# Will this change to a Trainium2 kernel pass its check?

The kernel runs 3 model parts in a row (gptneo, yuan, nllbd) on the 8 cores of one Trainium2 chip. It is written with Tile and Bass and kept as a source tree under src/, which a build step joins into one file. The check builds it, runs it in the instruction-level simulator with the race detector on, and compares the outputs with a reference. The source before the change passes.

## The change

~~~diff
--- a/src/common/layout.py
+++ b/src/common/layout.py
@@ -35,7 +35,6 @@
     **gptneo.BANKS,
     **yuan.BANKS,
     **nllbd.BANKS,
-    "warm_probs": (2, 1, "probs", "probs"),
     "warm_ln1": (4, 1, "ln1", "ln1"),
     "warm_self": (5, 1, "self", "selfproj"),
     "warm_soft": (4, 1, "selfmix", "selfmix"),
--- a/src/schedule.py
+++ b/src/schedule.py
@@ -4,6 +4,7 @@
 from src.nllbd import cross, final, memory, mlp, selfattn
 from src.nllbd import weights as nllbd_weights
 from src.yuan import keys, outproj, probs, qkv, scores, values
+from src.yuan.config import GROUPS
 def run(env):
     with env.tc.manual_schedule(), exchange.Exchange(env) as xch:
         k = consts.loads(env)
@@ -51,11 +52,20 @@
         vals.load(c)
     outproj.own_columns(env, y0)
     probs.prepare(env, k)
-    s_t = scores.run(env, q, cache)
     qkv.new_token(env, k, q)
+    p = probs.Softmax(env, k, q)
+    half = range(GROUPS // 2), range(GROUPS // 2, GROUPS)
+    scores.run(env, q, cache, p.s_t[0], 0, range(GROUPS))
+    p.load(0)
+    scores.run(env, q, cache, p.s_t[1], 1, half[0])
+    p.spread(0)
+    scores.run(env, q, cache, p.s_t[1], 1, half[1])
+    p.load(1)
+    p.operand(0)
+    p.spread(1)
+    p.operand(1)
     nllbd_weights.first(env)
     env.stream.store(env.outs[0][:, :], y0[:].rearrange("p r f -> p (r f)"))
-    p = probs.run(env, k, q, s_t)
     nllbd_weights.small(env, k)
     return vals.run(p)
 def _yuan_output(env, k, xch, mix):
--- a/src/yuan/plan.py
+++ b/src/yuan/plan.py
@@ -9,12 +9,12 @@
     "qk_rot": (142 * K, 2 * K, "rope", "keys3"),
     **{f"k_raw{i}": (152 * K + 8 * K * i, 8 * K, "load", "keys0") for i in range(3)},
     **{f"k_raw{i}": (56 * K - 8 * K * (i - 3), 8 * K, "keys0", "keys1") for i in (3, 4)},
-    **{f"k_raw{i}": (152 * K + 8 * K * (i - 5), 8 * K, "sum0", "keys3" if i == 7 else "keys2") for i in (5, 6, 7)},
+    **{f"k_raw{i}": (152 * K + 8 * K * (i - 5), 8 * K, "sum0", "keys2") for i in (5, 6, 7)},
     **{f"k_t{i}": (64 * K + 8 * K * i, 8 * K, "keys0" if i < 5 else "keys1" if i < 7 else "rope", "keys3") for i in range(8)},
-    "s_t": (112 * K, 1 * K, "probs", "probs"),
-    "p": (113 * K, 1 * K, "probs", "probs"),
-    "spread": (148 * K, 4 * K, "rope", "probs"),
-    "p_blk": (118 * K, 4 * K, "probs", "values"),
+    **{f"s_t{h}": (158 * K + 512 * h, 512, "keys3", "probs") for h in range(2)},
+    "p": (170 * K, 1 * K, "keys3", "probs"),
+    **{f"spread{h}": (148 * K + 2 * K * h, 2 * K, "keys2", "probs") for h in range(2)},
+    "p_blk": (171 * K, 4 * K, "keys3", "values"),
     **{f"v_raw{i}": (8 * K * i, 8 * K, "qkv", "values") for i in range(8)},
     **{f"w_o_{i}": (128 * K + 4 * K * i, 4 * K, "keys2", "crossout") for i in range(2)},
     "mix_t": (125 * K + 512, 512, "values", "crossout"),
@@ -26,7 +26,7 @@
     "v_new": (206 * K + 544, 1 * K, "qkv", "probs"),
     "q_bf": (144 * K, 512, "rope", "keys3"),
     "q_t": (204 * K + 544, 512, "qkv", "keys3"),
-    "pv_new": (122 * K, 512, "probs", "values"),
+    "pv_new": (175 * K, 512, "keys3", "values"),
     "dot_junk": (144 * K + 512, 512, "rope", "keys3"),
     "place": (201 * K + 768, 32, "load", "probs"),
     "trig": (202 * K + 384, 512, "load", "rope"),
@@ -34,14 +34,16 @@
 }
 BANKS = {
     "trig_t": (3, 1, "load", "load"),
-    **{f"k_t{i}": (4 + i, 1, "keys0", "keys3") for i in range(4)},
+    **{f"k_t{i}": (4 + i, 1, "keys0", "keys2") for i in range(4)},
     "h_t0": (0, 1, "qkv", "qkv"),
     "h_t1": (1, 1, "qkv", "qkv"),
     "qk": (2, 1, "qkv", "rope"),
-    "v": (3, 1, "qkv", "keys3"),
+    "v": (3, 1, "qkv", "keys2"),
     "q_t": (0, 1, "rope", "rope"),
-    "s_t": (0, 1, "keys2", "probs"),
-    "s": (1, 1, "probs", "probs"),
+    "s_t0": (0, 1, "keys3", "probs"),
+    "s_t1": (1, 1, "keys3", "probs"),
+    "s0": (2, 1, "keys3", "probs"),
+    "s1": (3, 1, "keys3", "probs"),
     **{f"p_t{i}": ((4, 5, 6, 7)[i], 1, "probs", "probs") for i in range(4)},
     "mix": (3, 1, "values", "part"),
     "yo0": (4, 1, "part", "part"),
--- a/src/yuan/probs.py
+++ b/src/yuan/probs.py
@@ -3,70 +3,59 @@
 from src.common.pipe import Step
 from src.common.softmax import exp_row, minus_max
 from src.common.turn import copy
-from src.common.warm import warm
 from src.yuan.config import GROUPS, HEADS, SEQS, SUB, U
-class Probs:
-    pass
 def prepare(env, k):
     nc = env.nc
-    k.spread = env.sbuf("spread", [P, HEADS, U, SEQS, HEADS, SUB])
-    nc.gpsimd.memset(k.spread[:].rearrange("p k u a h s -> p (k u a h s)"), 0.0)
+    k.spread = [env.sbuf(f"spread{h}", [P, U, SEQS, HEADS, SUB]) for h in range(HEADS)]
+    for t in k.spread:
+        nc.gpsimd.memset(t[:].rearrange("p u a h s -> p (u a h s)"), 0.0)
     k.place = env.sbuf("place", [P, SEQS], F32)
     nc.vector.tensor_reduce(
         out=k.place[:], in_=k.ident_f[:].rearrange("p (i a) -> p a i", a=SEQS), axis=AXIS.X, op=ALU.add
     )
-def run(env, k, q, s_t):
-    nc, stat = env.nc, k.stat
-    turned = env.sbuf("s_t", [P, HEADS, P], F32)
-    nc.vector.tensor_copy(out=turned[:], in_=s_t[:])
-    s = env.psum("s", [P, HEADS, P])
-    for head in range(HEADS):
-        nc.tensor.transpose(s[:, head, :], turned[:, head, :], k.ident_f[:])
-    warm(env, k, "warm_probs", 8)
-    shift, total, new, inv = stat[:, 34:36], stat[:, 36:38], stat[:, 38:40], stat[:, 40:42]
-    minus_max(env, shift, s[:], q.s_new_minus)
-    p = env.sbuf("p", [P, HEADS, P], F32)
-    for head in range(HEADS):
-        exp_row(env, p[:, head, :], s[:, head, :], shift[:, head : head + 1], total[:, head : head + 1])
-    nc.vector.tensor_tensor(out=new, in0=shift, in1=q.s_new_minus, op=ALU.subtract)
-    nc.scalar.activation(out=new, in_=new, func=ACT.Exp)
-    nc.vector.tensor_tensor(out=total, in0=total, in1=new, op=ALU.add)
-    nc.vector.reciprocal(out=inv, in_=total)
-    placed = stat[:, 42:50].rearrange("p (h a) -> p h a", h=HEADS)
-    nc.vector.tensor_tensor(
-        out=placed, in0=k.place[:].unsqueeze(1).to_broadcast([P, HEADS, SEQS]),
-        in1=inv.unsqueeze(2).to_broadcast([P, HEADS, SEQS]), op=ALU.mult,
-    )
-    rows = [p[:, head, :].rearrange("p (u s) -> p u s", u=U) for head in range(HEADS)]
-    nc.vector.tensor_tensor(
-        out=k.spread[:, 0, :, :, 0, :], in0=rows[0].unsqueeze(2).to_broadcast([P, U, SEQS, SUB]),
-        in1=placed[:, 0, :].unsqueeze(1).unsqueeze(3).to_broadcast([P, U, SEQS, SUB]), op=ALU.mult,
-    )
-    for a in range(SEQS):
-        nc.scalar.activation(
-            out=k.spread[:, 1, :, a, 1, :], in_=rows[1], func=ACT.Copy, scale=placed[:, 1, a : a + 1]
+class Softmax:
+    def __init__(self, env, k, q):
+        self.env, self.k, self.q = env, k, q
+        self.s_t = [env.psum(f"s_t{h}", [P, P]) for h in range(HEADS)]
+        self.turned = [env.sbuf(f"s_t{h}", [P, P], F32) for h in range(HEADS)]
+        self.p = env.sbuf("p", [P, HEADS, P], F32)
+        self.blk = env.sbuf("p_blk", [P, U, GROUPS, SEQS * HEADS])
+        self.pv = env.sbuf("pv_new", [P, HEADS, P])
+        self.inv = k.stat[:, 40:42]
+    def load(self, h):
+        self.env.nc.vector.tensor_copy(out=self.turned[h][:], in_=self.s_t[h][:])
+    def spread(self, h):
+        nc, stat = self.env.nc, self.k.stat
+        s = self.env.psum(f"s{h}", [P, P])
+        nc.tensor.transpose(s[:], self.turned[h][:], self.k.ident_f[:])
+        shift, total, new = (stat[:, at + h : at + h + 1] for at in (34, 36, 38))
+        minus, inv = self.q.s_new_minus[:, h : h + 1], self.inv[:, h : h + 1]
+        minus_max(self.env, shift, s[:], minus)
+        exp_row(self.env, self.p[:, h, :], s[:], shift, total)
+        nc.vector.tensor_tensor(out=new, in0=shift, in1=minus, op=ALU.subtract)
+        nc.scalar.activation(out=new, in_=new, func=ACT.Exp)
+        nc.vector.tensor_tensor(out=total, in0=total, in1=new, op=ALU.add)
+        nc.vector.reciprocal(out=inv, in_=total)
+        placed = stat[:, 42 + SEQS * h : 42 + SEQS * (h + 1)]
+        nc.vector.tensor_scalar(out=placed, in0=self.k.place[:], scalar1=inv, scalar2=None, op0=ALU.mult)
+        rows = self.p[:, h, :].rearrange("p (u s) -> p u s", u=U)
+        nc.vector.tensor_tensor(
+            out=self.k.spread[h][:, :, :, h, :], in0=rows.unsqueeze(2).to_broadcast([P, U, SEQS, SUB]),
+            in1=placed.unsqueeze(1).unsqueeze(3).to_broadcast([P, U, SEQS, SUB]), op=ALU.mult,
         )
-    nc.vector.tensor_tensor(out=new, in0=new, in1=inv, op=ALU.mult)
-    out = Probs()
-    out.pv = env.sbuf("pv_new", [P, HEADS, P])
-    for head in range(HEADS):
-        nc.scalar.activation(
-            out=out.pv[:, head, :], in_=q.v[:, head, :], func=ACT.Copy, scale=new[:, head : head + 1]
-        )
-    out.blk = env.sbuf("p_blk", [P, U, GROUPS, SEQS * HEADS])
-    _turn(env, k, out.blk)
-    return out
-def _turn(env, k, blk):
-    banks = [env.psum(f"p_t{b}", [P, 2, HEADS, P]) for b in range(U // 2)]
-    def fill(b):
-        for u in range(2):
-            for head in range(HEADS):
-                rows = k.spread[:, head, 2 * b + u, :, :, :].rearrange("p a h s -> p (a h s)")
-                last = env.nc.tensor.matmul(banks[b][:, u, head, :], rows, k.ident[:], start=True, stop=True)
-        return last
-    def empty(b):
-        out = blk[:, 2 * b : 2 * b + 2, :, :].rearrange("p u i (a h) -> p u (i a) h", h=HEADS)
-        return copy(env, b, out, banks[b][:].rearrange("p u h b -> p u b h"))
-    steps = [Step(banks[b], partial(fill, b), b % 2, partial(empty, b), b, blk) for b in range(U // 2)]
-    env.pipe.run("probs", steps, [k.spread, k.ident])
+        nc.vector.tensor_tensor(out=new, in0=new, in1=inv, op=ALU.mult)
+        nc.scalar.activation(out=self.pv[:, h, :], in_=self.q.v[:, h, :], func=ACT.Copy, scale=new)
+    def operand(self, h):
+        half = U // 2
+        banks = [self.env.psum(f"p_t{2 * h + b}", [P, half, P]) for b in range(2)]
+        out = self.blk[:].rearrange("p u i (a h) -> p u (i a) h", h=HEADS)
+        def fill(b):
+            for u in range(half):
+                rows = self.k.spread[h][:, half * b + u, :, :, :].rearrange("p a h s -> p (a h s)")
+                last = self.env.nc.tensor.matmul(banks[b][:, u, :], rows, self.k.ident[:], start=True, stop=True)
+            return last
+        def empty(b):
+            return copy(self.env, b, out[:, half * b : half * (b + 1), :, h], banks[b][:])
+        steps = [Step(banks[b], partial(fill, b), b, partial(empty, b), b, self.blk) for b in range(2)]
+        self.env.pipe.run("probs", steps, [self.k.spread[h], self.k.ident])
 
--- a/src/yuan/scores.py
+++ b/src/yuan/scores.py
@@ -1,16 +1,14 @@
-from src.common.env import P
-from src.yuan.config import CHUNK, G, GROUPS, HEADS, SEQS
-def run(env, q, keys):
-    s_t = env.psum("s_t", [P, HEADS, P])
+from src.yuan.config import CHUNK, HEADS, SEQS
+def run(env, q, keys, s_t, head, groups):
     def body():
-        for i in range(GROUPS):
-            for g in range(G):
-                b, head = SEQS * i + g // HEADS, g % HEADS
+        for i in groups:
+            for a in range(SEQS):
+                b = SEQS * i + a
                 last = env.nc.tensor.matmul(
-                    s_t[:, head, b : b + 1], keys.k_t[i // CHUNK][:, i % CHUNK, g, :], q.q_t[:, head, b : b + 1],
+                    s_t[:, b : b + 1], keys.k_t[i // CHUNK][:, i % CHUNK, a * HEADS + head, :], q.q_t[:, head, b : b + 1],
                     start=True, stop=True,
                 )
         return last
-    env.pipe.thin("scores", body, [*keys.k_t, q.q_t, s_t])
-    return s_t
+    chunks = sorted({i // CHUNK for i in groups})
+    env.pipe.thin("scores", body, [*(keys.k_t[c] for c in chunks), q.q_t, s_t])
 
~~~

## Review

The diff moves the score and softmax tiles of src/yuan/plan.py to new offsets, banks and phases and splits the softmax by head. Which files make up src/, so that the placement, pipe and phase code can be found?

~~~text
$ wc -l src/*
    1 src/NAME
  206 src/build.py
   27 src/common/arena.py
    6 src/common/combine.py
   79 src/common/consts.py
   27 src/common/env.py
   38 src/common/exchange.py
   50 src/common/layout.py
   40 src/common/norm.py
   40 src/common/pipe.py
    8 src/common/softmax.py
   31 src/common/stream.py
   33 src/common/turn.py
    9 src/common/warm.py
   10 src/gptneo/combine.py
   10 src/gptneo/config.py
   22 src/gptneo/down.py
   25 src/gptneo/plan.py
   27 src/gptneo/prologue.py
   26 src/gptneo/up.py
   10 src/main.py
   74 src/nllbd/attend.py
   13 src/nllbd/config.py
   23 src/nllbd/cross.py
    9 src/nllbd/final.py
   15 src/nllbd/fold.py
   37 src/nllbd/memory.py
   57 src/nllbd/mlp.py
   78 src/nllbd/plan.py
   44 src/nllbd/selfattn.py
   43 src/nllbd/weights.py
  103 src/schedule.py
   18 src/yuan/config.py
   39 src/yuan/keys.py
   51 src/yuan/outproj.py
   53 src/yuan/plan.py
   71 src/yuan/probs.py
   69 src/yuan/qkv.py
   15 src/yuan/scores.py
   32 src/yuan/values.py
 1569 total
~~~

Which offsets, sizes, first phases and last phases does src/yuan/plan.py give to each tile and bank before the change?

~~~text
$ cat -n src/yuan/plan.py | sed -n '1,60p'
1	K = 1024
2	BUFFERS = {
3	    **{f"w_{n}": (128 * K + 8 * K * i, 8 * K, "load", "qkv") for i, n in enumerate("qkv")},
4	    "y0_t": (120 * K, 4 * K, "qkv", "qkv"),
5	    "sq_junk": (124 * K, 4 * K, "qkv", "qkv"),
6	    "qk_s": (136 * K, 2 * K, "rope", "keys3"),
7	    "qk_cos": (138 * K, 2 * K, "rope", "keys3"),
8	    "qk_sin": (140 * K, 2 * K, "rope", "keys3"),
9	    "qk_rot": (142 * K, 2 * K, "rope", "keys3"),
10	    **{f"k_raw{i}": (152 * K + 8 * K * i, 8 * K, "load", "keys0") for i in range(3)},
11	    **{f"k_raw{i}": (56 * K - 8 * K * (i - 3), 8 * K, "keys0", "keys1") for i in (3, 4)},
12	    **{f"k_raw{i}": (152 * K + 8 * K * (i - 5), 8 * K, "sum0", "keys3" if i == 7 else "keys2") for i in (5, 6, 7)},
13	    **{f"k_t{i}": (64 * K + 8 * K * i, 8 * K, "keys0" if i < 5 else "keys1" if i < 7 else "rope", "keys3") for i in range(8)},
14	    "s_t": (112 * K, 1 * K, "probs", "probs"),
15	    "p": (113 * K, 1 * K, "probs", "probs"),
16	    "spread": (148 * K, 4 * K, "rope", "probs"),
17	    "p_blk": (118 * K, 4 * K, "probs", "values"),
18	    **{f"v_raw{i}": (8 * K * i, 8 * K, "qkv", "values") for i in range(8)},
19	    **{f"w_o_{i}": (128 * K + 4 * K * i, 4 * K, "keys2", "crossout") for i in range(2)},
20	    "mix_t": (125 * K + 512, 512, "values", "crossout"),
21	    "yo_part0": (32 * K, 2 * K, "part", "sum1"),
22	    "yo_part1": (34 * K, 2 * K, "crossfold", "final"),
23	    "y0_own": (203 * K, 512, "qkv", "final"),
24	    "y1_blk0": (204 * K, 288, "sum1", "sum1"),
25	    "y1_blk1": (204 * K + 288, 256, "sum1", "final"),
26	    "v_new": (206 * K + 544, 1 * K, "qkv", "probs"),
27	    "q_bf": (144 * K, 512, "rope", "keys3"),
28	    "q_t": (204 * K + 544, 512, "qkv", "keys3"),
29	    "pv_new": (122 * K, 512, "probs", "values"),
30	    "dot_junk": (144 * K + 512, 512, "rope", "keys3"),
31	    "place": (201 * K + 768, 32, "load", "probs"),
32	    "trig": (202 * K + 384, 512, "load", "rope"),
33	    "trig_b": (123 * K, 256, "load", "load"),
34	}
35	BANKS = {
36	    "trig_t": (3, 1, "load", "load"),
37	    **{f"k_t{i}": (4 + i, 1, "keys0", "keys3") for i in range(4)},
38	    "h_t0": (0, 1, "qkv", "qkv"),
39	    "h_t1": (1, 1, "qkv", "qkv"),
40	    "qk": (2, 1, "qkv", "rope"),
41	    "v": (3, 1, "qkv", "keys3"),
42	    "q_t": (0, 1, "rope", "rope"),
43	    "s_t": (0, 1, "keys2", "probs"),
44	    "s": (1, 1, "probs", "probs"),
45	    **{f"p_t{i}": ((4, 5, 6, 7)[i], 1, "probs", "probs") for i in range(4)},
46	    "mix": (3, 1, "values", "part"),
47	    "yo0": (4, 1, "part", "part"),
48	    "yo1": (5, 1, "part", "part"),
49	    "yo2": (0, 1, "crossfold", "crossfold"),
50	    "yo3": (1, 1, "crossfold", "crossfold"),
51	    "y1": (3, 1, "sum1", "sum1"),
52	    "y1b": (3, 1, "crossout", "crossout"),
53	}
~~~

src/yuan/plan.py places v in bank 3 until keys3 and k_raw7 at offset 152 K + 16 K until keys3; the change ends both at keys2. What does src/common/layout.py, a file of 50 lines, list as phase names and other buffers?

~~~text
$ grep -rnE '.*' src/common/layout.py
1:from src.gptneo import plan as gptneo
2:from src.nllbd import plan as nllbd
3:from src.yuan import plan as yuan
4:K = 1024
5:STAGES = (
6:    "load", "norm", "up", "down", "keys0", "sum0", "keys1", "qkv", "rope", "keys2", "keys3", "probs", "values", "part", "memory", "sum1",
7:    "ln1", "self", "selfproj", "selfmix", "crossfold", "ln2", "cross", "crossmix", "crossout", "ln3", "mlp", "mlpout", "final",
8:)
9:BUFFERS = {
10:    **gptneo.BUFFERS,
11:    **yuan.BUFFERS,
12:    **nllbd.BUFFERS,
13:    "rx_gptneo_parts": (176 * K, 4 * K, "load", "final"),
14:    "rx_gptneo_y": (180 * K, 4 * K, "load", "final"),
15:    "rx_yuan_parts0": (184 * K, 2 * K, "load", "final"),
16:    "rx_yuan_y0": (186 * K, 2 * K + 192, "load", "final"),
17:    "rx_yuan_parts1": (188 * K + 256, 2 * K, "load", "final"),
18:    "rx_yuan_y1": (190 * K + 256, 2 * K, "load", "final"),
19:    "rx_nllbd_self": (192 * K + 256, 2 * K, "load", "final"),
20:    "rx_nllbd_cross": (194 * K + 256, 2 * K, "load", "final"),
21:    "rx_nllbd_parts": (196 * K + 256, 2 * K, "load", "final"),
22:    "rx_nllbd_y": (198 * K + 256, 2 * K, "load", "final"),
23:    "zeros": (205 * K + 544, 1 * K, "load", "final"),
24:    "stat": (205 * K + 32, 256, "load", "final"),
25:    "ident": (200 * K + 256, 256, "load", "final"),
26:    "ident_f": (200 * K + 512, 512, "load", "final"),
27:    "ident_8": (205 * K + 288, 256, "load", "final"),
28:    "ones": (201 * K, 256, "load", "final"),
29:    "ones_8": (201 * K + 256, 256, "load", "final"),
30:    "causal": (201 * K + 512, 256, "load", "final"),
31:    "gains": (202 * K, 192, "load", "final"),
32:    "gains_b": (122 * K + 768, 96, "load", "load"),
33:}
34:BANKS = {
35:    **gptneo.BANKS,
36:    **yuan.BANKS,
37:    **nllbd.BANKS,
38:    "warm_probs": (2, 1, "probs", "probs"),
39:    "warm_ln1": (4, 1, "ln1", "ln1"),
40:    "warm_self": (5, 1, "self", "selfproj"),
(50 lines in all)
~~~

The listing gave src/schedule.py 103 lines. Where do keys, qkv, scores and probs stand in it before the change?

~~~text
$ cat -n src/schedule.py | sed -n '1,80p'
1	from src.common import consts, exchange
2	from src.common.warm import prepare, warm
3	from src.gptneo import combine, down, prologue, up
4	from src.nllbd import cross, final, memory, mlp, selfattn
5	from src.nllbd import weights as nllbd_weights
6	from src.yuan import keys, outproj, probs, qkv, scores, values
7	def run(env):
8	    with env.tc.manual_schedule(), exchange.Exchange(env) as xch:
9	        k = consts.loads(env)
10	        cache, vals = keys.Keys(env, k), values.Values(env, k)
11	        y0 = _gptneo(env, k, xch, cache)
12	        mix = _yuan_attention(env, k, y0, cache, vals)
13	        y1, stats, mem = _yuan_output(env, k, xch, mix)
14	        _nllbd(env, k, xch, mix, y1, stats, mem)
15	def _gptneo(env, k, xch, cache):
16	    prologue.loads(env)
17	    for c in range(3):
18	        cache.load(c)
19	    qkv.loads(env)
20	    consts.own_columns(env, k)
21	    consts.build(env, k)
22	    prepare(env, k)
23	    h = prologue.norm(env, k)
24	    k.vecs1.finish(k)
25	    consts.trig(env, k)
26	    hid = up.run(env, k, h)
27	    part = down.run(env, hid)
28	    for c in (3, 4):
29	        cache.load(c)
30	    parts = combine.send(env, xch, part)
31	    for c in range(3):
32	        cache.turn(c)
33	    for c in (5, 6, 7):
34	        cache.load(c)
35	    return combine.total(env, k, xch, parts)
36	def _yuan_attention(env, k, y0, cache, vals):
37	    for c in (3, 4):
38	        cache.turn(c)
39	    for c in range(6):
40	        vals.load(c)
41	    for c in (5, 6):
42	        cache.turn(c)
43	    q = qkv.project(env, k, y0)
44	    qkv.scale(env, k, q)
45	    qkv.turn(env, k, q)
46	    cache.turn(7)
47	    qkv.operand(env, k, q)
48	    nllbd_weights.memory(env)
49	    outproj.load(env, 0)
50	    for c in (6, 7):
51	        vals.load(c)
52	    outproj.own_columns(env, y0)
53	    probs.prepare(env, k)
54	    s_t = scores.run(env, q, cache)
55	    qkv.new_token(env, k, q)
56	    nllbd_weights.first(env)
57	    env.stream.store(env.outs[0][:, :], y0[:].rearrange("p r f -> p (r f)"))
58	    p = probs.run(env, k, q, s_t)
59	    nllbd_weights.small(env, k)
60	    return vals.run(p)
61	def _yuan_output(env, k, xch, mix):
62	    part = outproj.partial_sums(env, mix, 0)
63	    sent = outproj.send(xch, part, 0)
64	    k.gains3.finish()
65	    selfattn.fold_weights(env, k)
66	    k.vecs3.finish(k)
67	    mem = memory.turn(env, k)
68	    y1, stats = outproj.total(env, k, xch, sent, 0)
69	    selfattn.fold_biases(env, k)
70	    memory.keys_values(env, k, mem)
71	    warm(env, k, "warm_ln1", 5)
72	    return y1, stats, mem
73	def _nllbd(env, k, xch, mix, y1, stats, mem):
74	    store_half = lambda half, y: env.stream.store(
75	        env.outs[1][:, half * 1024 : (half + 1) * 1024].rearrange("p (r f) -> p r f", f=128), y
76	    )
77	    nllbd_weights.second(env, xch.rx["yuan_y0"])
78	    h = selfattn.norm(env, k, y1, stats)
79	    memory.store(env, k, mem)
80	    res, heads = selfattn.run(env, k, xch, y1, h)
~~~

The listing gave src/common/arena.py 27 lines. How does it turn the phase ranges of the plan into live tiles, and does it check for overlaps of bytes or banks?

~~~text
$ cat -n src/common/arena.py | sed -n '1,27p'
1	from src.common.layout import BANKS, BUFFERS, STAGES
2	BANK = 2048
3	SIZE = {"float32": 4, "bfloat16": 2}
4	def check():
5	    order = {s: i for i, s in enumerate(STAGES)}
6	    rows = [("sbuf", n, *r) for n, r in BUFFERS.items()] + [("psum", n, *r) for n, r in BANKS.items()]
7	    for i, (kind, name, at, size, first, last) in enumerate(rows):
8	        assert order[first] <= order[last], name
9	        for kind2, name2, at2, size2, first2, last2 in rows[:i]:
10	            bytes_meet = kind == kind2 and at < at2 + size2 and at2 < at + size
11	            lives_meet = order[first] <= order[last2] and order[first2] <= order[last]
12	            assert not (bytes_meet and lives_meet), f"{name} and {name2} share {kind} bytes while both live"
13	class Arena:
14	    def __init__(self, tc, stack):
15	        check()
16	        self._sbuf = stack.enter_context(tc.sbuf_pool(name="arena", bufs=1))
17	        self._psum = stack.enter_context(tc.psum_pool(name="banks", bufs=1))
18	    def sbuf(self, name, shape, dtype):
19	        at, size = BUFFERS[name][:2]
20	        need = SIZE[dtype.name] if hasattr(dtype, "name") else 4
21	        for n in shape[1:]:
22	            need *= n
23	        assert need <= size, f"{name} needs {need} bytes, the plan has {size}"
24	        return self._sbuf.tile(list(shape), dtype, name=name, tag=name, offset=at)
25	    def psum(self, name, shape, dtype):
26	        bank = BANKS[name][0]
27	        return self._psum.tile(list(shape), dtype, name=name, tag=name, offset=bank * BANK)
~~~

The listing gave src/common/pipe.py 40 lines. What do pipe.run and pipe.thin put on which engines, and how do they wait and signal for the tiles in their lists?

~~~text
$ cat -n src/common/pipe.py | sed -n '1,40p'
1	ENGINES = ("dve", "act")
2	SETS = 2
3	class Step:
4	    def __init__(self, bank, fill, turn, empty, ready, out):
5	        self.bank, self.fill, self.turn, self.empty, self.ready, self.out = bank, fill, turn, empty, ready, out
6	class Pipe:
7	    def __init__(self, tc):
8	        self.tc, self.nc, self.runs, self.thin_runs = tc, tc.nc, 0, 0
9	        self.sets = [{e: tc.alloc_semaphore(f"pipe_{e}{i}") for e in ("pe", *ENGINES)} for i in range(SETS)]
10	        self.thin_sem = tc.alloc_semaphore("thin")
11	    def run(self, name, steps, reads, empty_reads=()):
12	        nc, sem = self.nc, self.sets[self.runs % SETS]
13	        self.runs += 1
14	        with self.tc.tile_critical(name=f"{name}_{self.runs}", done=self._done(sem, steps, reads, empty_reads)):
15	            for step in steps:
16	                step.fill().then_inc(sem["pe"], 1)
17	            seen = {0: -1, 1: -1}
18	            for step in steps:
19	                if step.ready > seen[step.turn]:
20	                    (nc.scalar if step.turn else nc.vector).wait_ge(sem["pe"], step.ready + 1)
21	                    seen[step.turn] = step.ready
22	                step.empty().then_inc(sem[ENGINES[step.turn]], 1)
23	    def thin(self, name, body, tiles):
24	        self.thin_runs += 1
25	        with self.tc.tile_critical(name=f"{name}_thin{self.thin_runs}", done={(self.thin_sem, 1): [t[:] for t in tiles]}):
26	            body().then_inc(self.thin_sem, 1)
27	    @staticmethod
28	    def _done(sem, steps, reads, empty_reads):
29	        done = {(sem["pe"], len(steps)): [t[:] for t in reads]}
30	        last, count = {}, {0: 0, 1: 0}
31	        for step in steps:
32	            count[step.turn] += 1
33	            for tile in (step.bank, step.out):
34	                last[id(tile), step.turn] = tile, count[step.turn]
35	        for turn, n in count.items():
36	            for tile in empty_reads if n else ():
37	                last[id(tile), turn] = tile, n
38	        for (_, turn), (tile, n) in last.items():
39	            done.setdefault((sem[ENGINES[turn]], n), []).append(tile[:])
40	        return done
~~~

The listing gave src/yuan/qkv.py 69 lines. Where are v, s_new_minus and v_new written and read, and which tile does q.v name?

~~~text
$ cat -n src/yuan/qkv.py | sed -n '1,69p'
1	from src.common.env import ACT, ALU, BF16, F32, P
2	from src.common.norm import rms_scale
3	from src.common.stream import SHORT
4	from src.common.turn import turn_columns
5	from src.yuan.config import D, EPS, HEADS, KT, SCALE
6	class Query:
7	    pass
8	def loads(env):
9	    env.w_qkv = []
10	    for n in "qkv":
11	        w = env.sbuf("w_" + n, [P, KT, 256])
12	        env.stream.load(w, env.ins["yuan_w_" + n][:, :].rearrange("(p j) n -> p j n", p=P), longest=SHORT)
13	        env.w_qkv.append(w)
14	def project(env, k, y0):
15	    nc = env.nc
16	    flat = y0[:].rearrange("p r f -> p (r f)")
17	    junk = env.sbuf("sq_junk", [P, D])
18	    h = env.sbuf("y0_t", [P, KT, P])
19	    turn_columns(env, k, h, flat, ("h_t0", "h_t1"), k.gains["yuan_g_a"])
20	    rstd, rstd_q = rms_scale(env, k.stat, junk[:], flat, D, EPS, SCALE)
21	    qk, v = env.psum("qk", [P, 512]), env.psum("v", [P, 256])
22	    for j in range(KT):
23	        for acc, w in zip((qk[:, 0:256], qk[:, 256:512], v[:]), env.w_qkv):
24	            first = j == 0 and w is not env.w_qkv[1]
25	            nc.tensor.matmul(acc, h[:, j, :], w[:, j, :], start=first, stop=j == KT - 1, skip_group_check=True)
26	    out = Query()
27	    out.qk, out.v_acc, out.rstd, out.rstd_q = qk, v, rstd, rstd_q
28	    return out
29	def scale(env, k, out):
30	    out.s = env.sbuf("qk_s", [P, 4, 2, 64], F32)
31	    flat = out.s[:].rearrange("p h c e -> p (h c e)")
32	    for at, rstd in ((0, out.rstd_q), (256, out.rstd)):
33	        env.nc.scalar.activation(out=flat[:, at : at + 256], in_=out.qk[:, at : at + 256], func=ACT.Copy, scale=rstd)
34	def turn(env, k, out):
35	    nc = env.nc
36	    cos, sin = env.sbuf("qk_cos", [P, 4, 2, 64], F32), env.sbuf("qk_sin", [P, 4, 2, 64], F32)
37	    for i, t in enumerate((cos, sin)):
38	        trig = k.trig[:, i, :].unsqueeze(1).to_broadcast([P, 8, 64])
39	        nc.vector.tensor_tensor(
40	            out=t[:].rearrange("p h c e -> p (h c) e"), in0=out.s[:].rearrange("p h c e -> p (h c) e"), in1=trig,
41	            op=ALU.mult,
42	        )
43	    out.rot = env.sbuf("qk_rot", [P, 4, P], F32)
44	    nc.vector.tensor_tensor(out=out.rot[:, :, 0:64], in0=cos[:, :, 0, :], in1=sin[:, :, 1, :], op=ALU.subtract)
45	    nc.vector.tensor_tensor(out=out.rot[:, :, 64:128], in0=cos[:, :, 1, :], in1=sin[:, :, 0, :], op=ALU.add)
46	    out.q = env.sbuf("q_bf", [P, HEADS, P])
47	    nc.vector.tensor_copy(out=out.q[:], in_=out.rot[:, 0:2, :])
48	def operand(env, k, out):
49	    nc = env.nc
50	    turned = env.psum("q_t", [P, HEADS, P], BF16)
51	    for head in range(HEADS):
52	        nc.tensor.transpose(turned[:, head, :], out.q[:, head, :], k.ident[:])
53	    out.q_t = env.sbuf("q_t", [P, HEADS, P])
54	    nc.vector.tensor_copy(out=out.q_t[:], in_=turned[:])
55	def new_token(env, k, out):
56	    nc = env.nc
57	    out.v = env.sbuf("v_new", [P, HEADS, P], F32)
58	    nc.vector.tensor_scalar(
59	        out=out.v[:].rearrange("p h e -> p (h e)"), in0=out.v_acc[:], scalar1=out.rstd, scalar2=None, op0=ALU.mult
60	    )
61	    s_new = k.stat[:, 32:34]
62	    dots = env.sbuf("dot_junk", [P, P], F32)
63	    for head in range(HEADS):
64	        nc.vector.tensor_tensor_reduce(
65	            out=dots[:], in0=out.rot[:, head, :], in1=out.rot[:, 2 + head, :], scale=1.0, scalar=0.0, op0=ALU.mult,
66	            op1=ALU.add, accum_out=s_new[:, head : head + 1],
67	        )
68	    out.s_new_minus = k.stat[:, 56:58]
69	    nc.vector.tensor_scalar(out=out.s_new_minus, in0=s_new, scalar1=-1.0, scalar2=None, op0=ALU.mult)
~~~

The listing gave src/yuan/keys.py 39 lines. Which engines write k_t and read k_raw, and through which banks does the key work pass?

~~~text
$ cat -n src/yuan/keys.py | sed -n '1,39p'
1	from functools import partial
2	from src.common.env import BF16, P
3	from src.common.pipe import Step
4	from src.common.stream import SHORT
5	from src.common.turn import copy
6	from src.yuan.config import CHUNK, CHUNKS, E, G, SUB, U
7	BESIDE_EXCHANGES = 5
8	BESIDE_ROTARY = 7
9	def _engine(n):
10	    return 1 if n // CHUNK == BESIDE_ROTARY else (0, 1, 0, 0, 1, 0, 1, 0)[n % 8]
11	def groups_of(cache):
12	    return cache[:, :, :, :].rearrange("b k s e -> (b k s e)").rearrange("(i p x) -> p i x", p=P, x=U * E)
13	class Keys:
14	    def __init__(self, env, k):
15	        self.env, self.k = env, k
16	        self.src = groups_of(env.ins["yuan_k_past"])
17	        self.raw, self.k_t = {}, []
18	    def load(self, c):
19	        raw = self.raw[c] = self.env.sbuf(f"k_raw{c}", [P, CHUNK, U, E])
20	        flat, src = raw[:].rearrange("p i u e -> p i (u e)"), self.src[:, c * CHUNK : (c + 1) * CHUNK, :]
21	        if c < BESIDE_EXCHANGES:
22	            self.env.stream.loads(raw, [(flat[:, i, :], src[:, i, :]) for i in range(CHUNK)], SHORT)
23	        else:
24	            self.env.stream.load(raw, src, flat)
25	    def turn(self, c):
26	        k_t = self.env.sbuf(f"k_t{c}", [P, CHUNK, G, P])
27	        self.k_t.append(k_t)
28	        steps = []
29	        for i in range(CHUNK):
30	            n = c * CHUNK + i
31	            bank = self.env.psum(f"k_t{n % 4}", [P, G, U, SUB], BF16)
32	            steps.append(Step(bank, partial(self._fill, bank, c, i), _engine(n), partial(self._empty, bank, k_t, n), i, k_t))
33	        self.env.pipe.run("keys", steps, [self.raw[c], self.k.ident])
34	    def _fill(self, bank, c, i):
35	        for u in range(U):
36	            last = self.env.nc.tensor.transpose(bank[:, :, u, :], self.raw[c][:, i, u, :], self.k.ident[:])
37	        return last
38	    def _empty(self, bank, k_t, n):
39	        return copy(self.env, _engine(n), k_t[:, n % CHUNK, :, :], bank[:].rearrange("p g u s -> p g (u s)"))
~~~

src/common/arena.py asserts in check() on shared bytes or banks of overlapping phases, and tiles carry explicit offsets. The open hazards: new offsets 158 K to 176 K against the other plans, banks 0 to 3, pipe set parity, and thin waits. Which bytes and banks does src/nllbd/plan.py give from keys2 to values?

~~~text
$ cat -n src/nllbd/plan.py | sed -n '1,78p'
1	K = 1024
2	BUFFERS = {
3	    **{f"w_o3_{i}": (64 * K + 8 * K * i, 8 * K, "values", "selfmix") for i in range(2)},
4	    **{f"w_co3_{i}": (80 * K + 8 * K * i, 8 * K, "part", "crossmix") for i in range(2)},
5	    "w_up3": (96 * K, 8 * K, "part", "mlp"),
6	    "w_down3": (104 * K, 8 * K, "part", "mlp"),
7	    **{f"w_att3_{i}": (136 * K + 2 * K * i, 2 * K, "values", "cross") for i in range(4)},
8	    **{f"w_att3_{i}": (160 * K + 2 * K * (i - 4), 2 * K, "keys3", "ln1") for i in (4, 5)},
9	    "mem": (152 * K, 6 * K, "keys3", "memory"),
10	    "mem_t": (118 * K, 6 * K, "memory", "ln1"),
11	    "kc_t": (124 * K, 768, "self", "cross"),
12	    "vc": (124 * K + 768, 768, "self", "crossmix"),
13	    "rows3": (164 * K, 6 * K, "probs", "final"),
14	    "xn3": (0, 2 * K, "self", "mlp"),
15	    "h3": (2 * K, 2 * K, "self", "mlp"),
16	    "q3_t": (4 * K, 256, "self", "cross"),
17	    "k3_t": (4 * K + 256, 256, "self", "self"),
18	    "v3": (4 * K + 512, 256, "self", "selfmix"),
19	    "mix3": (4 * K + 768, 256, "selfmix", "crossmix"),
20	    "p3": (5 * K, 3 * K, "self", "crossmix"),
21	    "pn3": (8 * K, 1536, "self", "crossmix"),
22	    "pt3": (10 * K, 1536, "selfmix", "crossmix"),
23	    **{f"hid3_{m}": (12 * K + 256 * m, 256, "mlp", "mlpout") for m in range(4)},
24	    "part3": (13 * K, 2 * K, "mlp", "final"),
25	    "blk3": (15 * K, 256, "final", "final"),
26	    "res_b": (16 * K, 2 * K, "mlp", "mlp"),
27	    "wf3_0": (170 * K, 2 * K, "part", "selfproj"),
28	    "wf3_1": (172 * K, 2 * K, "part", "selfproj"),
29	    "wf3_2": (174 * K, 2 * K, "part", "selfproj"),
30	    "wf3_3": (158 * K, 2 * K, "crossfold", "cross"),
31	    "wf3_up": (40 * K, 8 * K, "crossout", "mlp"),
32	    "vecs3": (201 * K + 832, 64, "load", "final"),
33	    "gains3": (202 * K + 192, 192, "load", "final"),
34	    "vec_rows3": (148 * K, 256, "values", "part"),
35	    "gains3_b": (207 * K + 544, 96, "probs", "ln3"),
36	}
37	BANKS = {
38	    "vec_t3": (0, 1, "part", "part"),
39	    "mem_t0": (0, 1, "memory", "memory"),
40	    "mem_t1": (1, 1, "memory", "memory"),
41	    "mem_t2": (4, 1, "memory", "memory"),
42	    "kc": (5, 1, "ln2", "cross"),
43	    "vc": (2, 1, "ln2", "cross"),
44	    "res0": (6, 1, "selfmix", "mlp"),
45	    "res1": (7, 1, "selfmix", "mlp"),
46	    "res2": (5, 1, "selfmix", "mlp"),
47	    "fold_qkv": (2, 1, "ln1", "ln1"),
48	    "x3_t0": (0, 1, "self", "self"),
49	    "x3_t1": (1, 1, "self", "self"),
50	    "q3": (2, 1, "selfproj", "selfproj"),
51	    "k3": (3, 1, "selfproj", "selfproj"),
52	    "v3": (4, 1, "selfproj", "selfproj"),
53	    "s3_0": (0, 1, "selfmix", "selfmix"),
54	    "s3_1": (1, 1, "selfmix", "selfmix"),
55	    "p3_t": (2, 1, "selfmix", "selfmix"),
56	    "mix3": (3, 1, "selfmix", "selfmix"),
57	    "fold_cq": (3, 1, "crossfold", "crossfold"),
58	    "mem_t0": (0, 1, "memory", "memory"),
59	    "mem_t1": (1, 1, "memory", "memory"),
60	    "mem_t2": (2, 1, "memory", "memory"),
61	    "kc": (6, 1, "ln1", "self"),
62	    "vc": (7, 1, "ln1", "self"),
63	    "c_t0": (2, 1, "cross", "cross"),
64	    "c_t1": (3, 1, "cross", "cross"),
65	    "cq": (4, 1, "cross", "cross"),
66	    "cs_0": (2, 1, "crossmix", "crossmix"),
67	    "cs_1": (3, 1, "crossmix", "crossmix"),
68	    "cp_t": (4, 1, "crossmix", "crossmix"),
69	    "cmix": (0, 1, "crossmix", "crossmix"),
70	    "fold_up": (2, 1, "crossout", "crossout"),
71	    "m_t0": (0, 1, "ln3", "ln3"),
72	    "m_t1": (1, 1, "ln3", "ln3"),
73	    "hid3_0": (2, 1, "mlp", "mlp"),
74	    "hid3_1": (3, 1, "mlp", "mlp"),
75	    "part3_0": (4, 1, "mlpout", "mlpout"),
76	    "part3_1": (0, 1, "mlpout", "mlpout"),
77	    "blk3": (1, 1, "final", "final"),
78	}
~~~

src/common/pipe.py takes two semaphore sets in turn and waits for counts from step.ready + 1. The pipe lines show the waits but not how the tiles are released. What do docs/ say on tile_critical, its done map and the manual schedule?

~~~text
$ grep -rnE 'tile_critical|manual_schedule|done=' docs
(library or docs, not printed)
~~~

The plans read show no byte or bank overlap for the new ranges: mem ends at 158 K, w_att3_5 at 164 K, rows3 at 170 K, and wf3_0 at 170 K begins in part. The docs search pointed to docs/trainium-docs/programming-models/02-tile.md lines 118 to 184. How do values count from section entry, and who waits?

~~~text
$ cat -n docs/trainium-docs/programming-models/02-tile.md | sed -n '116,195p'
(library or docs, not printed)
~~~

The docs page says that with `done=` the listed values count from the section's entry, and that this core's increments of a listed semaphore wait until the count of the previous section is complete. What orders a tile against older users of the same bytes?

~~~text
$ cat -n docs/trainium-docs/programming-models/02-tile.md | sed -n '60,115p'
(library or docs, not printed)
~~~

The docs say that, for tiles placed with `offset=`, a first write waits for the last use of tiles written earlier on its bytes. Does the run agree that the changed kernel passes?

## Verdict

1. The change splits scores and softmax by head and moves tiles to 158 K, 170 K to 175.5 K and banks 0 to 3. Before, one s_t bank and one probs pipe run ordered them.
2. Bytes: mem ends at 158 K, w_att3 4 and 5 cover 160 K to 164 K, rows3 ends at 170 K, receive tiles begin at 176 K, and wf3_0 starts in part. k_raw5 to k_raw7 are last read by cache.turn(5) to cache.turn(7), whose done maps list them. This hazard is closed.
3. Banks: new_token, the reader of v in bank 3, now precedes s1; scale and operand read qk and q_t before s0 and s_t0. For tiles placed with `offset=`, Tile makes a first write wait for the last use of tiles written earlier on its bytes. This hazard is closed.
4. Thin runs: both half runs list s_t1, q_t and their own k_t chunks. The same engine increments, counts start at entry, and load(1) follows the second half. This hazard is closed.
5. Pipe sets: two probs runs take alternate sets; for semaphores listed in `done=`, Tile adds the entry count to the body's own constant waits and holds this core's increments until the count of the previous section is complete. This hazard is closed.
6. Queue order: each transpose waits for an earlier vector copy, and each copy for earlier matmuls, so no cycle appears. This hazard is closed.
7. Values: g becomes a * HEADS + head, the same column; foreign head slots of each spread stay zero, and p_blk receives the same elements.
8. Weighing most is the reuse of bank 3 and k_raw7 bytes; both come out ordered. The change likely passes.

Forecast: passes.

## The check

~~~text
tile_stack_gptneo_yuan_nllbd.py: 38 modules, 1400 lines
Relative error of output 0 in the simulator: 2.730e-03
Relative error of output 1 in the simulator: 4.047e-03
Relative error of output 2 in the simulator: 6.751e-03
1 passed
~~~

## What the pass rests on

The run passed, with relative errors from 2.7e-03 to 6.8e-03. In the section of operand, the pipe waits by step.ready alone order the scalar copy behind the second bank's matmuls. What do the docs say of the race detector?

~~~text
$ grep -rnE 'RaceCondition|race detector|potentially conflicting|uninitialized' docs
(library or docs, not printed)
~~~

Where do the sources under lib/concourse name RaceCondition or the read check, so that the form of failure of an early copy can be forecast?

~~~text
$ grep -rnE 'RaceCondition|potentially conflicting|race_detect' lib/concourse
(library or docs, not printed)
~~~

The source now holds the changed kernel. Which exact lines of src/yuan/probs.py build the steps of operand, with the ready count of each bank?

~~~text
$ cat -n src/yuan/probs.py | sed -n '18,61p'
18	        self.env, self.k, self.q = env, k, q
19	        self.s_t = [env.psum(f"s_t{h}", [P, P]) for h in range(HEADS)]
20	        self.turned = [env.sbuf(f"s_t{h}", [P, P], F32) for h in range(HEADS)]
21	        self.p = env.sbuf("p", [P, HEADS, P], F32)
22	        self.blk = env.sbuf("p_blk", [P, U, GROUPS, SEQS * HEADS])
23	        self.pv = env.sbuf("pv_new", [P, HEADS, P])
24	        self.inv = k.stat[:, 40:42]
25	    def load(self, h):
26	        self.env.nc.vector.tensor_copy(out=self.turned[h][:], in_=self.s_t[h][:])
27	    def spread(self, h):
28	        nc, stat = self.env.nc, self.k.stat
29	        s = self.env.psum(f"s{h}", [P, P])
30	        nc.tensor.transpose(s[:], self.turned[h][:], self.k.ident_f[:])
31	        shift, total, new = (stat[:, at + h : at + h + 1] for at in (34, 36, 38))
32	        minus, inv = self.q.s_new_minus[:, h : h + 1], self.inv[:, h : h + 1]
33	        minus_max(self.env, shift, s[:], minus)
34	        exp_row(self.env, self.p[:, h, :], s[:], shift, total)
35	        nc.vector.tensor_tensor(out=new, in0=shift, in1=minus, op=ALU.subtract)
36	        nc.scalar.activation(out=new, in_=new, func=ACT.Exp)
37	        nc.vector.tensor_tensor(out=total, in0=total, in1=new, op=ALU.add)
38	        nc.vector.reciprocal(out=inv, in_=total)
39	        placed = stat[:, 42 + SEQS * h : 42 + SEQS * (h + 1)]
40	        nc.vector.tensor_scalar(out=placed, in0=self.k.place[:], scalar1=inv, scalar2=None, op0=ALU.mult)
41	        rows = self.p[:, h, :].rearrange("p (u s) -> p u s", u=U)
42	        nc.vector.tensor_tensor(
43	            out=self.k.spread[h][:, :, :, h, :], in0=rows.unsqueeze(2).to_broadcast([P, U, SEQS, SUB]),
44	            in1=placed.unsqueeze(1).unsqueeze(3).to_broadcast([P, U, SEQS, SUB]), op=ALU.mult,
45	        )
46	        nc.vector.tensor_tensor(out=new, in0=new, in1=inv, op=ALU.mult)
47	        nc.scalar.activation(out=self.pv[:, h, :], in_=self.q.v[:, h, :], func=ACT.Copy, scale=new)
48	    def operand(self, h):
49	        half = U // 2
50	        banks = [self.env.psum(f"p_t{2 * h + b}", [P, half, P]) for b in range(2)]
51	        out = self.blk[:].rearrange("p u i (a h) -> p u (i a) h", h=HEADS)
52	        def fill(b):
53	            for u in range(half):
54	                rows = self.k.spread[h][:, half * b + u, :, :, :].rearrange("p a h s -> p (a h s)")
55	                last = self.env.nc.tensor.matmul(banks[b][:, u, :], rows, self.k.ident[:], start=True, stop=True)
56	            return last
57	        def empty(b):
58	            return copy(self.env, b, out[:, half * b : half * (b + 1), :, h], banks[b][:])
59	        steps = [Step(banks[b], partial(fill, b), b, partial(empty, b), b, self.blk) for b in range(2)]
60	        self.env.pipe.run("probs", steps, [self.k.spread[h], self.k.ident])
~~~

src/yuan/probs.py line 59 passes b as ready, which gives the scalar engine its wait for count 2. The library search pointed to lib/concourse/bass_interp.py lines 579 and 680; does line 579 show which error is reported when both a race and a failed read arise?

~~~text
$ cat -n lib/concourse/bass_interp.py | sed -n '560,615p'
(library or docs, not printed)
~~~

Do lib/concourse/bass_interp.py lines 672 to 730 rank a RaceCondition above a failed read?

~~~text
$ cat -n lib/concourse/bass_interp.py | sed -n '672,740p'
(library or docs, not printed)
~~~

The lines read keep a failure's type and text, but they did not show a ranking between a race and a failed read. src/yuan/probs.py line 59 gives bank 1 a ready count of 1. Does the run fail when that count is 0 and the scalar copy waits for the first bank alone?

In operand, line 59 of src/yuan/probs.py gives each step ready equal to b, so line 20 of src/common/pipe.py makes the scalar engine wait for pe count 2 before it copies the second bank. Copy and matmuls stand in the body of one `tile_critical` section, where the kernel itself has to order them. With ready 0 the scalar copy waits for count 1, reached after the first bank's matmuls, and no wait then orders it behind the four matmuls that fill the second bank. It should read that bank too early.

~~~diff
--- a/src/yuan/probs.py
+++ b/src/yuan/probs.py
@@ -56,6 +56,6 @@
             return last
         def empty(b):
             return copy(self.env, b, out[:, half * b : half * (b + 1), :, h], banks[b][:])
-        steps = [Step(banks[b], partial(fill, b), b, partial(empty, b), b, self.blk) for b in range(2)]
+        steps = [Step(banks[b], partial(fill, b), b, partial(empty, b), 0, self.blk) for b in range(2)]
         self.env.pipe.run("probs", steps, [self.k.spread[h], self.k.ident])
 
~~~

The build should pass and the run should fail at the scalar copy of p_t1, likely in the read check because its bytes were last written through k_t1; otherwise the race detector should name the matmul and the copy.

~~~text
tile_stack_gptneo_yuan_nllbd.py: 38 modules, 1400 lines
E   concourse.bass_interp.WorkerRaceCondition: Worker process crashed during simulation: 1 (exit code 1), 2 (exit code 1), 3 (exit code 1), 4 (exit code 1), 5 (exit code 1), 6 (exit code 1), 7 (exit code 1), 8 (exit code 1)
E   Worker 1 raised bass_rust.PsumBankConflict: PSUM bank conflict (core 0): Activation READ(p_t1_1469) and the earlier PE WRITE(p_t1_1469) both use PSUM bank 5, partitions 0-31, and nothing orders them: the earlier instruction is PE instruction #869 and engine Activation is only synchronized with PE instructions through #865. Two engines may not access one 2048-byte PSUM bank within the same 32-partition quadrant at the same time, reads included and whether or not their bytes overlap (here partitions 0-127 on PE and 0-127 on Activation): the bank is one single-ported RAM per partition and the hardware does not arbitrate. On trn2 the NEFF runs to completion and NRT reports TRAINIUM_NC_ERROR_TYPE_PSUM_COLLISION (NRT_EXEC_COMPLETED_WITH_ERR, code 1004), a colliding read can return corrupted data and a colliding Activation or DVE write is mostly dropped; measured for every pairing of a PE write, an Activation read or write and a DVE read or write in one block, clean across quadrants and across banks. Order the two with a semaphore wait, or put them on different banks. (neuron-cc's sched
E   Prior Instruction I-1479 :  PE Matmult out=[dt.float32@p_t1_1469_set+384:[[512, 128], [1, 128]]] in=[dt.bfloat16@ident_238_set:[[128, 128], [1, 128]], dt.bfloat16@spread0_1169_set+896:[[1024, 128], [1, 128]]] start_tensor_calc=True stop_tensor_calc=True tile_size=(128, 128) tile_position=(0, 0)  update:S[pipe_pe0]++1 layer=timed_kernel
E   Current Instruction I-1483 : ACT TensorCopy wait:S[pipe_act1]>=10 out=[dt.bfloat16@p_blk_1186_set+1024:[[2048, 128], [2, 512]]] in=[dt.float32@p_t1_1469_set:[[512, 128], [1, 512]]]  update:S[pipe_act0]++1 layer=timed_kernel
E   Prior WRITE AP: PhysicalAccessPattern(ap=[[512, 128], [1, 128]], offset=384, dtype=dt.float32, dynamic_ap_info=None, memref='p_t1_1469', memsetref='p_t1_1469_set', shape_register=None, bass_ap=None)
E   Current READ AP: PhysicalAccessPattern(ap=[[512, 128], [1, 512]], offset=0, dtype=dt.float32, dynamic_ap_info=None, memref='p_t1_1469', memsetref='p_t1_1469_set', shape_register=None, bass_ap=None)
E   Prior Instruction Traceback:
E     File "test_sim_stack_gptneo_yuan_nllbd.py", line 1161, in test_tile_stack_gptneo_yuan_nllbd
E       _rtest()
E     File "test_sim_stack_gptneo_yuan_nllbd.py", line 867, in test_tile_stack_gptneo_yuan_nllbd
E       _ret = tile_stack_gptneo_yuan_nllbd_kernel(tc, ins, outs)
E     File "src/main.py:10, in tile_stack_gptneo_yuan_nllbd_kernel
E       schedule__run(env)
E     File "src/schedule.py:13, in schedule__run
E       mix = schedule___yuan_attention(env, k, y0, cache, vals)
E     File "src/schedule.py:64, in schedule___yuan_attention
E       p.operand(0)
E     File "src/yuan/probs.py:60, in operand
E       self.env.pipe.run("probs", steps, [self.k.spread[h], self.k.ident])
E     File "src/common/pipe.py:16, in run
E       step.fill().then_inc(sem["pe"], 1)
E     File "src/yuan/probs.py:55, in fill
E       last = self.env.nc.tensor.matmul(banks[b][:, u, :], rows, self.k.ident[:], start=True, stop=True)
E   Current Instruction Traceback:
E     File "test_sim_stack_gptneo_yuan_nllbd.py", line 1161, in test_tile_stack_gptneo_yuan_nllbd
E       _rtest()
E     File "test_sim_stack_gptneo_yuan_nllbd.py", line 867, in test_tile_stack_gptneo_yuan_nllbd
E       _ret = tile_stack_gptneo_yuan_nllbd_kernel(tc, ins, outs)
E     File "src/main.py:10, in tile_stack_gptneo_yuan_nllbd_kernel
E       schedule__run(env)
E     File "src/schedule.py:13, in schedule__run
E       mix = schedule___yuan_attention(env, k, y0, cache, vals)
E     File "src/schedule.py:64, in schedule___yuan_attention
E       p.operand(0)
E     File "src/yuan/probs.py:60, in operand
E       self.env.pipe.run("probs", steps, [self.k.spread[h], self.k.ident])
E     File "src/common/pipe.py:22, in run
E       step.empty().then_inc(sem[common_pipe__ENGINES[step.turn]], 1)
E     File "src/yuan/probs.py:58, in empty
E       return common_turn__copy(self.env, b, out[:, half * b : half * (b + 1), :, h], banks[b][:])
E     File "src/common/turn.py:32, in common_turn__copy
E       return env.nc.scalar.copy(out=out, in_=in_)
E   (The other workers' errors are in this exception's `raised`, and on stderr.)
1 failed
~~~

## Why

In `operand` of src/yuan/probs.py, each `Step` passes its bank index as `ready`, so src/common/pipe.py line 20 makes the scalar engine wait for two `pe` increments of the section before it copies the second bank. With `ready` 0 for both banks, the run failed with `PsumBankConflict`: the Activation read of `p_t1` in bank 5 was synchronized with PE only through #865 and unordered with #869, a matmul into that bank. This bears out that one wait. The passing run does not isolate the moved offsets, the reuse of bank 3 or the split score sections.

In the probs pipe, copies whose wait count covered the fill of their own bank passed, and a scalar copy whose wait count covered only the previous bank's fill failed.

Read before the verdict: src/yuan/plan.py:1-60, src/schedule.py:1-80, src/common/arena.py:1-27, src/common/pipe.py:1-40, src/yuan/qkv.py:1-69, src/yuan/keys.py:1-39, src/nllbd/plan.py:1-78, docs/trainium-docs/programming-models/02-tile.md:116-195, docs/trainium-docs/programming-models/02-tile.md:60-115.
